# Will this change to a Trainium2 kernel pass its check?

The kernel runs 3 model parts in a row (wan, longf, mobilellm) on the 8 cores of one Trainium2 chip. It is written with Tile and Bass and kept as a source tree under src/, which a build step joins into one file. The check builds it, runs it in the instruction-level simulator with the race detector on, and compares the outputs with a reference. The source before the change passes.

## The change

~~~diff
--- a/src/longf/qkv.py
+++ b/src/longf/qkv.py
@@ -8,8 +8,8 @@
     kit.nc.gpsimd.memset(q[0:64, 1, :], 0.0)
 def over_rows(column, n=c.N):
     return column.unsqueeze(2).to_broadcast([128, column.shape[1], n])
-def gather(kit):
-    nc, x = kit.nc, kit.live["longf.x"]
+def gather(kit, x):
+    nc = kit.nc
     own = kit.sb("longf.x_own", [128, c.KT, c.N], BF16)
     nc.vector.tensor_copy(out=own[:], in_=x)
     kit.cross.gather("longf.x", [(kit.live["longf.xs"][:].rearrange("p r t i -> p r (t i)"),
--- a/src/schedule.py
+++ b/src/schedule.py
@@ -56,7 +56,6 @@
         kit.pid(engine)
     wan_mod.begin(kit)
     columns.begin(kit, "wan", [(f"wan.{n}", f"wan_{n}", t) for n, t in wan_plan.COLUMNS], nc.scalar)
-    kit.stream.run_ahead("wan.mod_in")
     wan_norm_in.begin(kit)
     kit.stream.run_ahead()
     consts.make(kit)
@@ -82,8 +81,10 @@
 def run(tc, ins, outs):
     kit = _open(tc, ins, outs)
     _begin(kit)
+    wan_mod.prepare(kit)
+    norms.tables(kit, kit.live["wan.silu"])
+    kit.in_order()
     wan_mod.first(kit)
-    norms.tables(kit, kit.live["wan.silu"])
     wan_norm_in.run(kit)
     columns.turn(kit, "wan")
     _begin_later(kit)
@@ -105,11 +106,9 @@
     wan_cross.run(kit)
     norm = wan_out.cross_attention(kit)
     kit.in_order()
-    wan_ffn.run(kit, norm)
+    wan_ffn.run(kit, norm, lambda y: longf_qkv.gather(kit, y[:, :longf_config.KT, wan_config.NEXT_FIRST:]))
     kit.in_order()
     norms.tables(kit)
-    kit.live["longf.x"] = kit.live["wan.y"][:, :longf_config.KT, wan_config.NEXT_FIRST:]
-    longf_qkv.gather(kit)
     longf_qkv.run(kit)
     kit.in_order()
     y0 = wan_emit.run(kit)
--- a/src/wan/ffn.py
+++ b/src/wan/ffn.py
@@ -21,7 +21,7 @@
     rows.ins = step.ins
     return hid
 SPEC = ffn.Spec("wan", c.KT, c.OWN, chunks(), _hidden, 4, "acc", resume=True, scale=lambda kit: kit.col["wan.gate2"])
-def run(kit, norm):
+def run(kit, norm, hand_on):
     nc, xT = kit.nc, kit.live["wan.xT"]
     h = kit.sb("wan.h2", [128, c.KT, c.OWN], BF16)
     with by_hand(kit):
@@ -30,10 +30,12 @@
     nc.vector.tensor_tensor(out=extra[:], in0=kit.col["wan.b_down"], in1=gate, op=ALU.mult)
     nc.gpsimd.tensor_tensor(out=xT[:], in0=xT[:], in1=extra[:].unsqueeze(2).to_broadcast([128, c.KT, c.OWN]), op=ALU.add)
     sums = ffn.run(kit, SPEC, h)
-    for t in range(c.KT):
-        nc.vector.scalar_tensor_tensor(out=xT[:, t, :], in0=sums[:, t, :], scalar=gate[:, t:t + 1], in1=xT[:, t, :],
-                                       op0=ALU.mult, op1=ALU.add)
     y, far = kit.sb("wan.y", [128, c.KT, c.OWN], BF16), kit.live["wan.ff_far"]
-    for t in (slice(0, 6), slice(6, 12)):
-        nc.vector.tensor_tensor(out=y[:, t], in0=far[:, t], in1=xT[:, t], op=ALU.add)
+    for half in (slice(0, 6), slice(6, 12)):
+        for t in range(half.start, half.stop):
+            nc.vector.scalar_tensor_tensor(out=xT[:, t, :], in0=sums[:, t, :], scalar=gate[:, t:t + 1], in1=xT[:, t, :],
+                                           op0=ALU.mult, op1=ALU.add)
+        nc.vector.tensor_tensor(out=y[:, half], in0=far[:, half], in1=xT[:, half], op=ALU.add)
+        if not half.start:
+            hand_on(y)
 
--- a/src/wan/mod.py
+++ b/src/wan/mod.py
@@ -17,7 +17,7 @@
     own = kit.sb("wan.mod_own", [128, 3], F32, turn)
     kit.nc.vector.tensor_copy(out=own[:], in_=ps[:])
     return own[:]
-def first(kit):
+def prepare(kit):
     nc, ident = kit.nc, kit.const["ident"]
     ps = kit.ps("small", [128, c.KT], BF16)
     nc.tensor.transpose(ps[:], kit.live["wan.cond"][:], ident[:c.KT, :c.KT])
@@ -29,10 +29,11 @@
     for i in (1, 4):
         at = bias[:, 12 * i:12 * i + 12]
         nc.vector.tensor_single_scalar(out=at, in_=at, scalar=1.0, op=ALU.add)
+def first(kit):
     all_ = kit.live["wan.mod_in"]
     kit.cross.gather("wan.mod_in", [(all_[:], _own(kit, 0, _product(kit, "mod_in", "small")))])
     flat = all_[:].rearrange("p r f -> p (r f)")
-    nc.vector.tensor_tensor(out=flat, in0=flat, in1=bias[:, :24], op=ALU.add)
+    kit.nc.vector.tensor_tensor(out=flat, in0=flat, in1=kit.live["wan.mod_bias"][:, :24], op=ALU.add)
     kit.col |= {"wan.shift1": flat[:, 0:12], "wan.gain1": flat[:, 12:24]}
 def rest(kit):
     all_, ps, pairs = kit.live["wan.mod_rest"], {}, []
~~~

## Review

The diff removes run_ahead("wan.mod_in") from src/schedule.py, moves norms.tables ahead of wan_mod.first, adds an in_order, and hands longf gather to wan_ffn. From those hunks, what order do _open, _begin and run give the calls around them, and where do in_order and run_ahead stand?

~~~text
$ cat -n src/schedule.py | sed -n '28,107p'
28	from src.mobilellm import ffn as mobile_ffn
29	from src.mobilellm import out_proj as mobile_out
30	from src.mobilellm import plan as mobile_plan
31	from src.mobilellm import qkv as mobile_qkv
32	RING_BYTES, LANES = 9 * 12288, 4
33	HOLDS = ("wan.mod_in", "wan.cq2", "mobilellm.q0", "longf.down0", "longf.down1", "mobilellm.gate0")
34	LIMIT = 207 * 1024
35	STAGES = ["begin", "wan.mod", "wan.norm", "wan.qkv", "wan.attend", "wan.mix", "wan.out", "wan.cross", "wan.cout",
36	          "wan.ffn", "longf.qkv", "wan.emit", "longf.attend", "longf.out", "longf.ffn", "mobilellm.norm", "mobilellm.qkv",
37	          "longf.emit", "mobilellm.attend", "mobilellm.out", "mobilellm.ffn", "mobilellm.emit", "end"]
38	def _loads():
39	    out = wan_plan.loads()
40	    at = [load.key for load in out].index("wan.down1") + 1
41	    return out[:at] + mobile_plan.early_loads() + out[at:] + longf_plan.loads() + mobile_plan.loads()
42	def _open(tc, ins, outs):
43	    kit = Kit(tc, tc.nc, {name: t[:] for name, t in ins.items()}, outs)
44	    bufs = [*consts.buffers(), *wan_plan.buffers(), *longf_plan.buffers(), *mobile_plan.buffers(), 
45	            *exchange.buffers(wan_plan.INBOX + wan_plan.INBOX_2 + longf_plan.INBOX + mobile_plan.INBOX)]
46	    bufs += columns.buffers("later", "wan.norm", "wan.out", "mobilellm.ffn")
47	    banks = wan_plan.BANKS | longf_plan.BANKS | mobile_plan.BANKS
48	    kit.arena = Arena(tc, STAGES, bufs, banks, RING_BYTES, LIMIT)
49	    kit.stream = Stream(kit, _loads(), RING_BYTES, LANES, HOLDS)
50	    kit.cross = Exchange(kit)
51	    kit.cross.open(wan_plan.INBOX, [], wan_plan.EXCHANGES)
52	    return kit
53	def _begin(kit):
54	    nc = kit.nc
55	    for engine in (nc.sync, nc.gpsimd):
56	        kit.pid(engine)
57	    wan_mod.begin(kit)
58	    columns.begin(kit, "wan", [(f"wan.{n}", f"wan_{n}", t) for n, t in wan_plan.COLUMNS], nc.scalar)
59	    kit.stream.run_ahead("wan.mod_in")
60	    wan_norm_in.begin(kit)
61	    kit.stream.run_ahead()
62	    consts.make(kit)
63	    positions.half(kit, "wan.half")
64	def _begin_later(kit):
65	    nc = kit.nc
66	    wan_cross_kv.begin(kit)
67	    wan_mix.begin(kit)
68	    later = [(f"longf.{n}", f"longf_{n}", t) for n, t in longf_plan.COLUMNS]
69	    later += [(f"mobilellm.{n}", f"mobilellm_{n}", t) for n, t in mobile_plan.COLUMNS]
70	    columns.begin(kit, "later", later, nc.gpsimd)
71	    columns.begin_pair(kit, "longf.pair_bias", ["longf_b_q", "longf_b_k", "longf_b_v"], longf_config.PAIRS, nc.gpsimd)
72	    positions.begin(kit, "mobilellm", mobile_config.SEGMENTS, 2)
73	    mobile_qkv.begin(kit)
74	def _prepare_later(kit):
75	    columns.turn(kit, "later")
76	    columns.turn_pair(kit, "longf.pair_bias", 3)
77	    longf_qkv.begin(kit)
78	    longf_attend.begin(kit)
79	    positions.causal_mask(kit, "mobilellm", 128)
80	    mobile_qkv.tables(kit)
81	    mobile_qkv.zeros(kit)
82	def run(tc, ins, outs):
83	    kit = _open(tc, ins, outs)
84	    _begin(kit)
85	    wan_mod.first(kit)
86	    norms.tables(kit, kit.live["wan.silu"])
87	    wan_norm_in.run(kit)
88	    columns.turn(kit, "wan")
89	    _begin_later(kit)
90	    turns, gaps = wan_cross_kv.steps(kit)
91	    wan_qkv.run(kit, turns)
92	    wan_attend.run(kit, gaps + wan_mod.rest(kit))
93	    kit.in_order()
94	    wan_mod.rest_arrived(kit)
95	    wan_mix.own_rows(kit)
96	    wan_mix.run(kit)
97	    kit.cross.open(wan_plan.INBOX_2 + longf_plan.INBOX + mobile_plan.INBOX,
98	                   wan_plan.STAGE + longf_plan.STAGE + mobile_plan.STAGE,
99	                   ["wan.h_swap", "wan.ff_swap", "longf.x", "wan.emit", "longf.mix", "mobilellm.kv",
100	                    "longf.emit", "mobilellm.h_swap", "mobilellm.ff_swap", "mobilellm.emit"])
101	    wan_cross_kv.scale(kit)
102	    wan_out.self_attention(kit)
103	    _prepare_later(kit)
104	    kit.in_order()
105	    wan_cross.run(kit)
106	    norm = wan_out.cross_attention(kit)
107	    kit.in_order()
~~~

src/schedule.py lines 53 to 63 put wan_mod.begin, columns.begin on nc.scalar, run_ahead("wan.mod_in") and run_ahead in that order; lines 85 to 88 follow. The diff splits first in src/wan/mod.py; which tiles, PSUM names and engines do begin, _product, _own and first use?

~~~text
$ cat -n src/wan/mod.py | sed -n '1,65p'
1	from functools import partial
2	from src.common import loads
3	from src.common.kit import ACT, ALU, BF16, F32
4	from src.common.matmul import chain
5	from src.wan import config as c
6	TILES = 6 * c.KT
7	def begin(kit):
8	    for name, source, n in (("wan.cond", kit.ins["wan_cond"][0], c.KT), ("wan.mod_bias_rows", kit.ins["wan_b_mod"], TILES)):
9	        rows = kit.sb(name, [n, 128], BF16)
10	        loads.start(kit, kit.nc.scalar, name, rows, [(rows[:], source.rearrange("(t p) -> t p", p=128))])
11	def _product(kit, key, group):
12	    w, ps, cond = kit.stream.take(f"wan.{key}"), kit.ps(group, [128, 3]), kit.live["wan.condT"]
13	    for j in range(3):
14	        chain(kit.nc, ps[:, j:j + 1], [(w[:, t, 128 * j:128 * j + 128], cond[:, t:t + 1]) for t in range(c.KT)])
15	    return ps
16	def _own(kit, turn, ps):
17	    own = kit.sb("wan.mod_own", [128, 3], F32, turn)
18	    kit.nc.vector.tensor_copy(out=own[:], in_=ps[:])
19	    return own[:]
20	def first(kit):
21	    nc, ident = kit.nc, kit.const["ident"]
22	    ps = kit.ps("small", [128, c.KT], BF16)
23	    nc.tensor.transpose(ps[:], kit.live["wan.cond"][:], ident[:c.KT, :c.KT])
24	    cond = kit.sb("wan.condT", [128, c.KT], BF16)
25	    kit.live["wan.silu"] = nc.scalar.activation(out=cond[:], in_=ps[:], func=ACT.Silu)
26	    ps, bias = kit.ps("small", [128, TILES], BF16), kit.sb("wan.mod_bias", [128, TILES], F32)
27	    nc.tensor.transpose(ps[:], kit.live["wan.mod_bias_rows"][:TILES, :], ident[:TILES, :TILES])
28	    nc.vector.tensor_copy(out=bias[:], in_=ps[:])
29	    for i in (1, 4):
30	        at = bias[:, 12 * i:12 * i + 12]
31	        nc.vector.tensor_single_scalar(out=at, in_=at, scalar=1.0, op=ALU.add)
32	    all_ = kit.live["wan.mod_in"]
33	    kit.cross.gather("wan.mod_in", [(all_[:], _own(kit, 0, _product(kit, "mod_in", "small")))])
34	    flat = all_[:].rearrange("p r f -> p (r f)")
35	    nc.vector.tensor_tensor(out=flat, in0=flat, in1=bias[:, :24], op=ALU.add)
36	    kit.col |= {"wan.shift1": flat[:, 0:12], "wan.gain1": flat[:, 12:24]}
37	def rest(kit):
38	    all_, ps, pairs = kit.live["wan.mod_rest"], {}, []
39	    def product(i):
40	        ps[i] = _product(kit, f"mod_rest{i}", "gap")
41	    def own(i):
42	        pairs.append((all_[:, i], _own(kit, i + 1, ps[i])))
43	        if i == 1:
44	            kit.cross.gather("wan.mod_rest", pairs)
45	    return [(partial(product, i), partial(own, i)) for i in range(2)]
46	def rest_arrived(kit):
47	    flat = kit.live["wan.mod_rest"][:].rearrange("p a r f -> p (a r f)")
48	    kit.nc.vector.tensor_tensor(out=flat, in0=flat, in1=kit.live["wan.mod_bias"][:, 24:], op=ALU.add)
49	    for i, name in enumerate(("gate1", "shift2", "gain2", "gate2")):
50	        kit.col[f"wan.{name}"] = flat[:, 12 * i:12 * i + 12]
~~~

src/wan/mod.py lines 20 to 36 take three PSUM tiles of group "small" (lines 22, 26 and, through _product, 33), besides wan.condT, wan.mod_bias and wan.mod_own. The hazards are shared bytes, the copy source longf.x, PSUM banks and queue order. Where does src/ name run_ahead, in_order, tables, longf.x, wan.y and wan.mod tiles of the diff?

~~~text
$ grep -rnE 'run_ahead|def in_order|in_order\(|def tables|longf\.x\b|longf\.xs|longf\.x_own|wan\.y"|wan\.xT"|wan\.ff_far|wan\.mod_in|wan\.mod_bias|wan\.silu|by_hand' src
src/wan/mix.py:14:    nc, x, xT = kit.nc, kit.live["wan.xown"], kit.sb("wan.xT", [128, c.KT, c.OWN], F32)
src/wan/cross.py:5:from src.common.pipeline import by_hand, skewed
src/wan/cross.py:12:    with by_hand(kit):
src/wan/plan.py:14:    out = [my_columns("wan.mod_in", "wan_w_mod", c.KT, 0, 384)]
src/wan/plan.py:23:INBOX = [("wan.mod_in", [128, 8, 3], F32, "begin", "wan.norm"), ("wan.mod_rest", [128, 2, 8, 3], F32, "begin", "wan.emit"),
src/wan/plan.py:28:EXCHANGES = ["wan.mod_in", "wan.mod_rest", "wan.ckv", "wan.ssq_k", "wan.ssq_q", "wan.swap_k", "wan.swap_v", "wan.mix"]
src/wan/plan.py:37:        Buf("wan.mod_bias_rows", 256, "begin", "wan.mod"), Buf("wan.mod_bias", 288, "wan.mod", "wan.out"),
src/wan/plan.py:57:        Buf("wan.xT", 2 * tile, "wan.mix", "wan.emit"), Buf("wan.xb", tile, "wan.out", "wan.cross"),
src/wan/plan.py:65:        Buf("wan.y", tile, "wan.ffn", "longf.out"), Buf("wan.yrow", 3072, "wan.emit", "mobilellm.norm"),
src/wan/mod.py:8:    for name, source, n in (("wan.cond", kit.ins["wan_cond"][0], c.KT), ("wan.mod_bias_rows", kit.ins["wan_b_mod"], TILES)):
src/wan/mod.py:25:    kit.live["wan.silu"] = nc.scalar.activation(out=cond[:], in_=ps[:], func=ACT.Silu)
src/wan/mod.py:26:    ps, bias = kit.ps("small", [128, TILES], BF16), kit.sb("wan.mod_bias", [128, TILES], F32)
src/wan/mod.py:27:    nc.tensor.transpose(ps[:], kit.live["wan.mod_bias_rows"][:TILES, :], ident[:TILES, :TILES])
src/wan/mod.py:32:    all_ = kit.live["wan.mod_in"]
src/wan/mod.py:33:    kit.cross.gather("wan.mod_in", [(all_[:], _own(kit, 0, _product(kit, "mod_in", "small")))])
src/wan/mod.py:48:    kit.nc.vector.tensor_tensor(out=flat, in0=flat, in1=kit.live["wan.mod_bias"][:, 24:], op=ALU.add)
src/wan/ffn.py:4:from src.common.pipeline import Section, by_hand
src/wan/ffn.py:25:    nc, xT = kit.nc, kit.live["wan.xT"]
src/wan/ffn.py:27:    with by_hand(kit):
src/wan/ffn.py:36:    y, far = kit.sb("wan.y", [128, c.KT, c.OWN], BF16), kit.live["wan.ff_far"]
src/wan/out_proj.py:4:from src.common.pipeline import by_hand
src/wan/out_proj.py:7:    with by_hand(kit):
src/wan/out_proj.py:17:    nc, mixes, xT = kit.nc, kit.live["wan.mixes"], kit.live["wan.xT"]
src/wan/out_proj.py:31:    nc, mix, xT, bias = kit.nc, kit.live["wan.cmix"], kit.live["wan.xT"], kit.col["wan.b_co"]
src/wan/qkv.py:5:from src.common.pipeline import by_hand, skewed
src/wan/qkv.py:74:    with by_hand(kit):
src/wan/emit.py:4:    rows = emit.turn_back(kit, "wan.yrow", kit.live["wan.y"], c.KT, c.OWN)
src/mobilellm/qkv.py:5:from src.common.pipeline import by_hand
src/mobilellm/qkv.py:18:def tables(kit):
src/mobilellm/qkv.py:50:    with by_hand(kit):
src/schedule.py:33:HOLDS = ("wan.mod_in", "wan.cq2", "mobilellm.q0", "longf.down0", "longf.down1", "mobilellm.gate0")
src/schedule.py:59:    kit.stream.run_ahead("wan.mod_in")
src/schedule.py:61:    kit.stream.run_ahead()
src/schedule.py:86:    norms.tables(kit, kit.live["wan.silu"])
src/schedule.py:93:    kit.in_order()
src/schedule.py:99:                   ["wan.h_swap", "wan.ff_swap", "longf.x", "wan.emit", "longf.mix", "mobilellm.kv",
src/schedule.py:104:    kit.in_order()
src/schedule.py:107:    kit.in_order()
src/schedule.py:109:    kit.in_order()
src/schedule.py:111:    kit.live["longf.x"] = kit.live["wan.y"][:, :longf_config.KT, wan_config.NEXT_FIRST:]
(70 lines in all)
~~~

The list gave buffers in src/wan/plan.py: line 23 for wan.mod_in, 37 for wan.mod_bias_rows and wan.mod_bias, 65 for wan.y; definitions of run_ahead and in_order fell beyond the 40 lines. Which sizes, stages and loads does that file give these tiles?

~~~text
$ cat -n src/wan/plan.py | sed -n '10,80p'
10	def chunks():
11	    widths = [min(128, c.FF_HERE - at) for at in range(0, c.FF_HERE, 128)]
12	    return [widths[i:i + c.FF_CHUNK] for i in range(0, len(widths), c.FF_CHUNK)]
13	def loads():
14	    out = [my_columns("wan.mod_in", "wan_w_mod", c.KT, 0, 384)]
15	    out += [rows(f"wan.{n}", f"wan_w_{n}", 0, c.KT, 0, 384) for n in ("k", "q", "v", "ck", "cv")]
16	    out += [my_columns(f"wan.mod_rest{i}", "wan_w_mod", c.KT, 3072 * (i + 1), 384) for i in range(2)]
17	    out += [rows(f"wan.{n}{i}", f"wan_w_{n}", 0, c.KT, 512 * i, 512) for n in ("o", "cq", "co") for i in range(3)]
18	    for i, widths in enumerate(chunks()):
19	        t = c.FF_CHUNK * i
20	        out.append(rows(f"wan.up{i}", "wan_w_up", 0, c.KT, 128 * t, sum(widths)))
21	        out.append(rows(f"wan.down{i}", "wan_w_down", t, len(widths), 0, c.D, widths[-1]))
22	    return out
23	INBOX = [("wan.mod_in", [128, 8, 3], F32, "begin", "wan.norm"), ("wan.mod_rest", [128, 2, 8, 3], F32, "begin", "wan.emit"),
24	         ("wan.ck", [128, 8, 3, 128], BF16, "begin", "wan.cross"),
25	         ("wan.cv", [128, 8, 384], BF16, "begin", "wan.cross"), ("wan.ck_ssqs", [128, 4, 2, 128], F32, "begin", "wan.out"),
26	         ("wan.ssqs_k", [128, 8, 4], F32, "begin", "wan.qkv"), ("wan.ssqs_q", [128, 8, 4], F32, "begin", "wan.attend"), ("wan.kT_far", [128, 3, 512], BF16, "begin", "wan.attend"),
27	         ("wan.v_far", [128, 4, 384], BF16, "begin", "wan.attend"), ("wan.mixes", [128, 8, 3, 64], BF16, "begin", "wan.out")]
28	EXCHANGES = ["wan.mod_in", "wan.mod_rest", "wan.ckv", "wan.ssq_k", "wan.ssq_q", "wan.swap_k", "wan.swap_v", "wan.mix"]
29	STAGE = [("wan.stage", [8, c.OWN, c.D])]
30	INBOX_2 = [(f"wan.{n}_far", [128, c.KT, c.OWN], BF16, "wan.out", "wan.ffn") for n in ("h", "ff")]
31	def buffers():
32	    tile = 2 * c.KT * 128
33	    out = columns.buffers("wan", "begin", "begin", "wan.emit")
34	    out += [
35	        Buf("wan.cond", 256, "begin", "wan.mod"), Buf("wan.condT", 32, "wan.mod", "wan.attend"),
36	        Buf("wan.mod_own", 12, "wan.mod", "wan.attend", 3),
37	        Buf("wan.mod_bias_rows", 256, "begin", "wan.mod"), Buf("wan.mod_bias", 288, "wan.mod", "wan.out"),
38	        Buf("wan.mem", 3072, "wan.norm", "wan.qkv"), Buf("wan.memT", tile, "wan.qkv", "wan.attend"),
39	        Buf("wan.ck_own", 768, "wan.qkv", "wan.mix"), Buf("wan.cv_own", 768, "wan.qkv", "wan.mix"),
40	        Buf("wan.ck_sq", 256, "wan.attend", "wan.attend", 3), Buf("wan.ck_ssq", 512, "wan.attend", "wan.mix"),
41	        Buf("wan.ck_gain", 12, "wan.qkv", "wan.attend"),
42	        Buf("wan.ck_rstd", 1024, "wan.mix", "wan.cross"),
43	        Buf("wan.xrow", 3072, "begin", "wan.norm", 4), Buf("wan.xhat", 3072, "wan.norm", "wan.norm", 2),
44	        Buf("wan.bn", 96, "wan.norm", "wan.norm", 4), Buf("wan.hT", 4 * tile, "wan.norm", "wan.qkv"),
45	        Buf("wan.trig_rows", 512, "begin", "wan.norm", 2), Buf("wan.trig_twice", 1024, "wan.norm", "wan.norm", 2),
46	        Buf("wan.cos", 1024, "wan.norm", "wan.qkv"), Buf("wan.sin", 1024, "wan.norm", "wan.qkv"),
47	        Buf("wan.pre", 1024, "wan.qkv", "wan.qkv", 3), Buf("wan.sq", 1024, "wan.qkv", "wan.qkv", 3),
48	        Buf("wan.rope.a", 2048, "wan.qkv", "wan.qkv", 2), Buf("wan.rope.b", 2048, "wan.qkv", "wan.qkv", 2),
49	        Buf("wan.qT", 3072, "wan.qkv", "wan.attend"), Buf("wan.kT", 3072, "wan.qkv", "wan.attend"),
50	        Buf("wan.v", 3072, "wan.qkv", "wan.attend"), Buf("wan.ssq_k", 16, "wan.qkv", "wan.attend"), Buf("wan.ssq_q", 16, "wan.qkv", "wan.attend"),
51	        Buf("wan.half", 4, "begin", "wan.attend"),
52	        Buf("wan.ssq_sum", 48, "wan.qkv", "wan.attend", 2),
53	        Buf("wan.rstd_k", 16, "wan.qkv", "wan.qkv"), Buf("wan.rstd_q", 16, "wan.attend", "wan.attend"), Buf("wan.diag", 512, "wan.qkv", "wan.qkv", 2),
54	        Buf("wan.small", 16, "wan.attend", "wan.attend", 4), Buf("wan.p", 2048, "wan.attend", "wan.attend", 3),
55	        Buf("wan.pT", 8192, "wan.attend", "wan.attend", 2), Buf("wan.mix", 3072, "wan.attend", "wan.mix"),
56	        Buf("wan.xown", 3072, "wan.norm", "wan.mix"), Buf("wan.bias_o", 48, "wan.mix", "wan.out"),
57	        Buf("wan.xT", 2 * tile, "wan.mix", "wan.emit"), Buf("wan.xb", tile, "wan.out", "wan.cross"),
58	        Buf("wan.cqT", tile, "wan.cross", "wan.cross"), Buf("wan.cq_sq", tile, "wan.cross", "wan.cross"),
59	        Buf("wan.cq_rstd", 4, "wan.cross", "wan.cross"),
60	        Buf("wan.cs.small", 16, "wan.cross", "wan.cross", 4), Buf("wan.cp", 1024, "wan.cross", "wan.cross", 3),
61	        Buf("wan.cpT", 1024, "wan.cross", "wan.cross", 3), Buf("wan.cmix", tile, "wan.cross", "wan.cout"),
62	        Buf("wan.h2", tile, "wan.ffn", "wan.ffn"), Buf("wan.hid_own", 1024, "wan.ffn", "wan.ffn", 3), Buf("wan.hid_far", 1024, "wan.ffn", "wan.ffn", 3),
63	        Buf("wan.ff_out", 2 * c.KT * c.OWN, "wan.ffn", "wan.emit"),
64	        Buf("wan.bias_down", 48, "wan.ffn", "wan.ffn"),
65	        Buf("wan.y", tile, "wan.ffn", "longf.out"), Buf("wan.yrow", 3072, "wan.emit", "mobilellm.norm"),
66	    ]
67	    return out + norms.buffers("wan.n2", c.KT, c.OWN, "wan.cout", "wan.ffn")
~~~

src/wan/plan.py line 33 gives columns.buffers("wan") stages begin, begin and wan.emit, while columns.turn in src/schedule.py line 88 now follows wan_mod.first and in_order. Which row and column buffers do columns.buffers, begin and turn place, with what stages and PSUM group?

~~~text
$ cat -n src/common/columns.py | sed -n '1,60p'
1	import concourse.bass as bass
2	from src.common import loads
3	from src.common.arena import Buf
4	from src.common.kit import BF16, F32
5	def buffers(name, first, turned, last):
6	    return [Buf(f"{name}.rows", 256, first, turned), Buf(f"{name}.cols", 512, turned, last)]
7	def begin(kit, name, vectors, engine):
8	    rows, at, moves = kit.sb(f"{name}.rows", [128, 128], BF16), 0, []
9	    if any(kit.ins[source].shape[0] % 128 for _, source, _ in vectors):
10	        kit.nc.vector.memset(rows[:], 0.0)
11	    for _, source, n in vectors:
12	        vector, full = kit.ins[source], kit.ins[source].shape[0] // 128
13	        moves.append((rows[at:at + full, :], vector[:128 * full].rearrange("(t p) -> t p", p=128)))
14	        if full < n:
15	            moves.append((rows[at + full:at + n, :vector.shape[0] - 128 * full], vector[128 * full:].unsqueeze(0)))
16	        at += n
17	    loads.start(kit, engine, f"{name}.rows", rows, moves)
18	    kit.live[f"{name}.vectors"] = vectors
19	def turn(kit, name):
20	    vectors, at = kit.live[f"{name}.vectors"], 0
21	    cols = kit.sb(f"{name}.cols", [128, 128], F32)
22	    for key, _, n in vectors:
23	        kit.col[key] = cols[:, at:at + n]
24	        at += n
25	    turn_rows(kit, kit.live[f"{name}.rows"], cols, at)
26	def turn_rows(kit, rows, cols, count):
27	    ps = kit.ps("small", [128, count], BF16)
28	    kit.nc.tensor.transpose(ps[:], rows[:count, :], kit.const["ident"][:count, :count])
29	    kit.nc.vector.tensor_copy(out=cols[:, :count], in_=ps[:])
30	def begin_pair(kit, name, sources, pairs, engine):
31	    rows, at = kit.sb(f"{name}_rows", [128, 128], BF16), bass.ds(kit.pid(engine) % pairs * 128, 128)
32	    loads.start(kit, engine, name, rows, [(rows[i:i + 1, :], kit.ins[s][at].unsqueeze(0)) for i, s in enumerate(sources)])
33	def turn_pair(kit, name, count):
34	    turn_rows(kit, kit.live[f"{name}_rows"], kit.sb(name, [128, count], F32), count)
~~~

src/common/columns.py line 6 places wan.rows with first and last stage begin, though turn reads it later; turn_rows also takes PSUM "small". Line 3 names src/common/arena.py. How does the arena place buffers that share bytes?

~~~text
$ cat -n src/common/arena.py | sed -n '1,80p'
1	from contextlib import ExitStack
2	from dataclasses import dataclass
3	import concourse.bass as bass
4	from src.common.kit import F32
5	BANK = 2048
6	GRAIN = 32
7	@dataclass(frozen=True)
8	class Buf:
9	    name: str
10	    bytes: int
11	    first: str
12	    last: str
13	    copies: int = 1
14	    @property
15	    def slot(self):
16	        return -(-self.bytes // GRAIN) * GRAIN
17	def place(stages, bufs, base):
18	    at = {name: i for i, name in enumerate(stages)}
19	    done, out = [], {}
20	    for b in sorted(bufs, key=lambda b: (at[b.first], -b.slot * b.copies)):
21	        lo, hi, size = at[b.first], at[b.last], b.slot * b.copies
22	        assert lo <= hi, b
23	        busy = sorted((o, o + n) for o, n, x, y in done if not (y < lo or hi < x))
24	        spot = base
25	        for start, end in busy:
26	            if spot + size <= start:
27	                break
28	            spot = max(spot, end)
29	        done.append((spot, size, lo, hi))
30	        out[b.name] = spot
31	    return out, max(o + n for o, n, _, _ in done)
32	class Arena:
33	    def __init__(self, tc, stages, bufs, banks, ring_bytes, limit):
34	        self.bufs = {b.name: b for b in bufs}
35	        assert len(self.bufs) == len(bufs), "two buffers of one name"
36	        self.at, top = place(stages, bufs, ring_bytes)
37	        assert top <= limit, f"the plan needs {top} bytes per partition, {limit} are there"
38	        self.top, self.banks, self.turns = top, banks, dict.fromkeys(banks, 0)
39	        self.stack = ExitStack()
40	        self.sbuf = self.stack.enter_context(tc.tile_pool(name="arena", bufs=1))
41	        self.psum = self.stack.enter_context(tc.tile_pool(name="banks", bufs=1, space=bass.MemoryType.PSUM))
42	        self.count = 0
43	    def close(self):
44	        self.stack.close()
45	    def _name(self, name):
46	        self.count += 1
47	        return f"{name.replace('.', '_')}_{self.count}"
48	    def sb(self, name, shape, dtype, turn=0):
49	        b = self.bufs[name]
50	        return self.raw(name, shape, dtype, self.at[name] + turn % b.copies * b.slot, b.bytes)
51	    def raw(self, name, shape, dtype, offset, room):
52	        size = (4 if dtype == F32 else 2)
53	        for n in shape[1:]:
54	            size *= n
55	        assert size <= room, f"{name}: {size} bytes do not fit into {room}"
56	        name = self._name(name)
57	        return self.sbuf.tile(list(shape), dtype, offset=offset, name=name, tag=name)
58	    def ps(self, group, shape, dtype=F32):
59	        size = (4 if dtype == F32 else 2)
60	        for n in shape[1:]:
61	            size *= n
62	        run = -(-size // BANK)
63	        ring = self.banks[group]
64	        turn = self.turns[group]
65	        if turn % len(ring) + run > len(ring):
66	            turn += len(ring) - turn % len(ring)
67	        first = ring[turn % len(ring)]
68	        self.turns[group] = turn + run
69	        name = self._name("ps_" + group)
70	        return self.psum.tile(list(shape), dtype, offset=first * BANK, name=name, tag=name)
~~~

src/common/arena.py lines 17 to 31 place by declared stages and size, so a tile taken before its stage can share bytes: hand_on takes longf.x_own while wan.ff_far is still to be read. arena.py line 4 names src/common/kit.py: what do its sb, in_order and pid do for order?

~~~text
$ cat -n src/common/kit.py | sed -n '1,75p'
1	from dataclasses import dataclass, field
2	from typing import Any
3	from concourse import mybir
4	BF16 = mybir.dt.bfloat16
5	F32 = mybir.dt.float32
6	ACT = mybir.ActivationFunctionType
7	ALU = mybir.AluOpType
8	AX = mybir.AxisListType
9	@dataclass
10	class Kit:
11	    tc: Any
12	    nc: Any
13	    ins: dict
14	    outs: list
15	    arena: Any = None
16	    stream: Any = None
17	    cross: Any = None
18	    const: dict = field(default_factory=dict)
19	    col: dict = field(default_factory=dict)
20	    live: dict = field(default_factory=dict)
21	    pids: dict = field(default_factory=dict)
22	    def sb(self, name, shape, dtype, turn=0):
23	        self.live[name] = self.arena.sb(name, shape, dtype, turn)
24	        return self.live[name]
25	    def pid(self, engine):
26	        if engine.engine not in self.pids:
27	            self.pids[engine.engine] = engine.partition_id()
28	        return self.pids[engine.engine]
29	    def in_order(self):
30	        self.tc.no_sync_barrier()
31	    def ps(self, group, shape, dtype=F32):
32	        return self.arena.ps(group, shape, dtype)
~~~

kit.py lines 22 to 32 show that in_order is tc.no_sync_barrier, that ps passes to the arena, and that sb does so too and keeps the tile in kit.live. The stage of longf.x_own against wan.ffn and the config sizes are open. Which buffers touch longf.qkv or longf.x, and what are KT, NEXT_FIRST, OWN, BANKS and the hold code?

~~~text
$ grep -rnE '"longf\.(x|xs|x_own|qkv)"|longf\.x|^(KT|D|OWN|N|NEXT_FIRST|D, .*|.*KT.*|.*NEXT_FIRST.*) = |BANKS = |"wan\.ffn", "(longf|wan\.emit)|holds|def (take|run_ahead|tables|open|gather)|"wan\.cout", "wan\.ffn"' src
src/wan/config.py:1:D = 1536
src/wan/config.py:2:KT = D // 128
src/wan/config.py:14:OWN = 2 * MINE
src/wan/config.py:15:NEXT_FIRST = 48
src/wan/plan.py:8:BANKS = {"mm": (0, 1, 2), "tr": (3, 4), "st": (5,), "small": (6, 7), "xt": (0, 1, 2, 3, 4, 5), "sc": (0, 1, 2, 3),
src/wan/plan.py:63:        Buf("wan.ff_out", 2 * c.KT * c.OWN, "wan.ffn", "wan.emit"),
src/wan/plan.py:65:        Buf("wan.y", tile, "wan.ffn", "longf.out"), Buf("wan.yrow", 3072, "wan.emit", "mobilellm.norm"),
src/wan/plan.py:67:    return out + norms.buffers("wan.n2", c.KT, c.OWN, "wan.cout", "wan.ffn")
src/mobilellm/config.py:1:D = 1152
src/mobilellm/config.py:2:KT = D // 128
src/mobilellm/config.py:12:N = 64
src/mobilellm/plan.py:7:BANKS = {"bmm": (0, 1, 2), "bsc": (0, 1, 2, 3), "btp": (4, 5), "bmix": (6, 7), "bacc": (4, 5, 6, 7), "bup": (0, 1, 2, 3)}
src/mobilellm/qkv.py:18:def tables(kit):
src/schedule.py:36:          "wan.ffn", "longf.qkv", "wan.emit", "longf.attend", "longf.out", "longf.ffn", "mobilellm.norm", "mobilellm.qkv",
src/schedule.py:99:                   ["wan.h_swap", "wan.ff_swap", "longf.x", "wan.emit", "longf.mix", "mobilellm.kv",
src/schedule.py:111:    kit.live["longf.x"] = kit.live["wan.y"][:, :longf_config.KT, wan_config.NEXT_FIRST:]
src/common/stream.py:38:    def __init__(self, kit, loads, ring_bytes, lanes, holds):
src/common/stream.py:43:        self.holds = [self.index[key] for key in holds] + [len(loads)]
src/common/stream.py:77:    def run_ahead(self, most=None):
src/common/stream.py:78:        end = self.holds[0] + 1 if most is None else self.index[most] + 1
src/common/stream.py:83:        self.holds.pop(0)
src/common/stream.py:86:    def take(self, key, keep=False):
src/common/exchange.py:20:    def open(self, inbox, stages, names):
src/common/exchange.py:39:    def gather(self, name, pairs, pattern=REPEAT):
src/common/norms.py:11:def tables(kit, after=None):
src/longf/config.py:1:D = 768
src/longf/config.py:2:KT = D // 128
src/longf/config.py:12:N = 80
src/longf/config.py:13:NEXT_FIRST = 16
src/longf/plan.py:7:BANKS = {"lmm": (0, 1, 2), "lqkv": (0, 1, 2, 3), "lsc": (0, 1), "ltp": (2, 3), "lmix": (4, 5, 6, 7), "lacc": (6, 7),
src/longf/plan.py:12:    out = [pair_columns("longf.qkv", ["longf_w_q", "longf_w_k", "longf_w_v"], c.KT, c.PAIRS),
src/longf/plan.py:18:INBOX = [("longf.xs", [128, 8, c.KT, c.N], BF16, "wan.out", "longf.qkv"), ("longf.mixes", [128, 8, c.N], BF16, "wan.out", "longf.out")]
src/longf/plan.py:25:        Buf("longf.x_own", tile, "longf.qkv", "longf.out"),
src/longf/plan.py:26:        Buf("longf.k", 2 * c.ROWS, "longf.qkv", "longf.attend"), Buf("longf.vT", 2 * c.ROWS, "longf.qkv", "longf.qkv"),
src/longf/plan.py:27:        Buf("longf.v", 2 * c.ROWS, "longf.qkv", "longf.attend"),
src/longf/plan.py:30:        Buf("longf.res", 2 * tile, "longf.qkv", "longf.ffn"), Buf("longf.x1", tile, "longf.out", "longf.ffn"),
src/longf/ffn.py:27:    nc, x1, res = kit.nc, kit.live["longf.x1"], kit.live["longf.res"]
src/longf/out_proj.py:12:    x1 = kit.sb("longf.x1", [128, c.KT, c.N], BF16)
src/longf/qkv.py:11:def gather(kit):
src/longf/qkv.py:12:    nc, x = kit.nc, kit.live["longf.x"]
(44 lines in all)
~~~

longf.x_own starts at longf.qkv (src/longf/plan.py line 25); its overlap with wan.ff_far stays open. Nearer: prepare takes wan.condT and wan.mod_bias before in_order, columns.turn reads wan.rows after it. Which buffers in src/ start at begin or wan.mod, and which end at begin, leaving a hole?

~~~text
$ grep -rnE '"begin"|, "wan\.mod",|"wan\.mod"\)|def buffers|columns\.buffers|exchange\.buffers|return .*Buf\(' src
src/wan/plan.py:23:INBOX = [("wan.mod_in", [128, 8, 3], F32, "begin", "wan.norm"), ("wan.mod_rest", [128, 2, 8, 3], F32, "begin", "wan.emit"),
src/wan/plan.py:24:         ("wan.ck", [128, 8, 3, 128], BF16, "begin", "wan.cross"),
src/wan/plan.py:25:         ("wan.cv", [128, 8, 384], BF16, "begin", "wan.cross"), ("wan.ck_ssqs", [128, 4, 2, 128], F32, "begin", "wan.out"),
src/wan/plan.py:26:         ("wan.ssqs_k", [128, 8, 4], F32, "begin", "wan.qkv"), ("wan.ssqs_q", [128, 8, 4], F32, "begin", "wan.attend"), ("wan.kT_far", [128, 3, 512], BF16, "begin", "wan.attend"),
src/wan/plan.py:27:         ("wan.v_far", [128, 4, 384], BF16, "begin", "wan.attend"), ("wan.mixes", [128, 8, 3, 64], BF16, "begin", "wan.out")]
src/wan/plan.py:31:def buffers():
src/wan/plan.py:33:    out = columns.buffers("wan", "begin", "begin", "wan.emit")
src/wan/plan.py:35:        Buf("wan.cond", 256, "begin", "wan.mod"), Buf("wan.condT", 32, "wan.mod", "wan.attend"),
src/wan/plan.py:36:        Buf("wan.mod_own", 12, "wan.mod", "wan.attend", 3),
src/wan/plan.py:37:        Buf("wan.mod_bias_rows", 256, "begin", "wan.mod"), Buf("wan.mod_bias", 288, "wan.mod", "wan.out"),
src/wan/plan.py:43:        Buf("wan.xrow", 3072, "begin", "wan.norm", 4), Buf("wan.xhat", 3072, "wan.norm", "wan.norm", 2),
src/wan/plan.py:45:        Buf("wan.trig_rows", 512, "begin", "wan.norm", 2), Buf("wan.trig_twice", 1024, "wan.norm", "wan.norm", 2),
src/wan/plan.py:51:        Buf("wan.half", 4, "begin", "wan.attend"),
src/mobilellm/plan.py:32:def buffers():
src/mobilellm/plan.py:34:    return [Buf(f"mobilellm.w_{n}", 2 * c.KT * 384, "wan.cout", "mobilellm.qkv") for n in EARLY] + [
src/schedule.py:35:STAGES = ["begin", "wan.mod", "wan.norm", "wan.qkv", "wan.attend", "wan.mix", "wan.out", "wan.cross", "wan.cout",
src/schedule.py:45:            *exchange.buffers(wan_plan.INBOX + wan_plan.INBOX_2 + longf_plan.INBOX + mobile_plan.INBOX)]
src/schedule.py:46:    bufs += columns.buffers("later", "wan.norm", "wan.out", "mobilellm.ffn")
src/common/consts.py:3:FIRST, LAST = "begin", "end"
src/common/consts.py:5:def buffers():
src/common/consts.py:7:    return [Buf(f"const.{n}", b, FIRST, LAST) for n, b in sizes.items()]
src/common/columns.py:5:def buffers(name, first, turned, last):
src/common/columns.py:6:    return [Buf(f"{name}.rows", 256, first, turned), Buf(f"{name}.cols", 512, turned, last)]
src/common/exchange.py:9:def buffers(inbox):
src/common/norms.py:6:def buffers(name, tiles, n, first, last):
src/common/norms.py:7:    return [Buf(f"{name}.xb", 2 * tiles * n, first, last), Buf(f"{name}.c", 4 * tiles * n, first, last),
src/longf/plan.py:20:def buffers():
~~~

That list gives wan.rows as the one begin-to-begin buffer, a 256-byte hole; by arena.py sorting mod_bias (288) does not fit, mod_own takes 0 to 96, condT 96 to 128. Both lie on wan.rows, unread until turn. What do the docs say of no_sync_barrier, release and overlapping tiles?

~~~text
$ grep -rnE 'no_sync_barrier|overlap.*(tile|release|offset)|(tile|release|offset).*overlap|program order|[Dd]eadlock' docs
(library or docs, not printed)
~~~

The docs search pointed to docs/trainium-docs/programming-models/02-tile.md, lines 48 and 62, on hand-placed tiles that overlap and on a refused compile with a deadlock. Does the rule make the write of wan.condT wait for a read of wan.rows that is written later in the source?

~~~text
$ cat -n docs/trainium-docs/programming-models/02-tile.md | sed -n '44,72p'
(library or docs, not printed)
~~~

It does: by 02-tile.md line 48 a tile placed with offset= (arena.py line 57) holds its first write until the tiles written before it on those bytes were last used, so wan.condT waits for the transpose of wan.rows in turn. Does the library let that transpose, behind no_sync_barrier, be scheduled before the activation in front of it?

~~~text
$ grep -rnE 'def no_sync_barrier|no_sync_barrier.*(order|before|after|sched|engine)|NoSyncBarrier|(order|before|after|sched|engine).*no_sync_barrier' lib/concourse
(library or docs, not printed)
~~~

lib/concourse/tile_rust.pyi lines 823 to 824 declare no_sync_barrier, but the lines shown do not say whether a later transpose may be scheduled in front of it; that it may not is likely, from the name in_order. Does the check on the changed kernel end in a deadlock?

## Verdict

1. The change puts wan.condT and wan.mod_bias (prepare) before kit.in_order() and columns.turn after it. Before, no in_order stood between _begin and line 93 of src/schedule.py.
2. src/common/columns.py line 6 and src/wan/plan.py line 33 give wan.rows (256 bytes) the stage begin only; the grep shows no other begin-only buffer, so its bytes are the hole free at wan.mod.
3. arena.py line 20 sorts by first stage, then by falling size: wan.mod_bias (288) does not fit; wan.mod_own (3 slots of 32 = 96) takes 0 to 96; wan.condT (32) takes 96 to 128 of wan.rows.
4. 02-tile.md line 48: a tile placed with offset= holds its first write until the tiles written before it on those bytes were last used. The activation at src/wan/mod.py line 25 therefore waits for the transpose at columns.py line 28. Before, the scheduler could likely pull that transpose forward; now the barrier (kit.py line 30) likely forbids it, while the activation must come before the barrier. That is a cycle. The exact barrier rule was not read.
5. wan.mod_own also lies on wan.rows, but its write and turn both follow the barrier, so they likely can still be reordered.
6. Open: longf.x_own (stage longf.qkv) may lie on wan.ff_far, still read after hand_on; stream holds without run_ahead("wan.mod_in"); other users of longf.x. None was read through; the cycle in step 4 weighs most and comes first.

Forecast: deadlock.

## The check

~~~text
tile_stack_wan_longf_mobilellm.py: 45 modules, 1862 lines
E   concourse.bass_interp.DeadlockException: Deadlock detected!
E   Tile wan_condT_30_225 (needed by I-226, InstActivation from src/wan/mod.py:25) is waiting for a slot of tag 'wan_condT_30' (without tag= or offset=, a tile's tag is its name) of pool 'arena' (bufs=1); live tiles on the bytes of that tag's free slots: wan_rows_13_127.
E   If tiles on the same bytes must be live at the same time, give one of them other bytes, for example with offset= or a larger ring window.
Core 0 deadlocked waiting for tile slot wan_condT_30_225 (space=SB, bytes=4096, tag=Some("wan_condT_30_arena_95")) in I-226
(cores stuck: [0]; every core's waits and its program are in check.log)
1 failed
~~~

## Finding the cause

The answer is yes: wan_condT_30 waits at the build for wan_rows_13, whose reader is columns.turn behind in_order. A cure may put the turn in front of prepare, where the PSUM "small" ring order matters. Which lines in src/ take "small" tiles, and which call columns.turn?

~~~text
$ grep -rnE '"small"|columns\.turn|norms\.tables|turn_rows|kit\.in_order' src
src/wan/norm_in.py:23:        ps, out = kit.ps("small", [128, c.HALF], BF16), kit.sb(f"wan.{name}", [128, c.HALF], BF16)
src/wan/plan.py:8:BANKS = {"mm": (0, 1, 2), "tr": (3, 4), "st": (5,), "small": (6, 7), "xt": (0, 1, 2, 3, 4, 5), "sc": (0, 1, 2, 3),
src/wan/mod.py:22:    ps = kit.ps("small", [128, c.KT], BF16)
src/wan/mod.py:26:    ps, bias = kit.ps("small", [128, TILES], BF16), kit.sb("wan.mod_bias", [128, TILES], F32)
src/wan/mod.py:34:    kit.cross.gather("wan.mod_in", [(all_[:], _own(kit, 0, _product(kit, "mod_in", "small")))])
src/schedule.py:74:    columns.turn(kit, "later")
src/schedule.py:75:    columns.turn_pair(kit, "longf.pair_bias", 3)
src/schedule.py:85:    norms.tables(kit, kit.live["wan.silu"])
src/schedule.py:86:    kit.in_order()
src/schedule.py:89:    columns.turn(kit, "wan")
src/schedule.py:94:    kit.in_order()
src/schedule.py:105:    kit.in_order()
src/schedule.py:108:    kit.in_order()
src/schedule.py:110:    kit.in_order()
src/schedule.py:111:    norms.tables(kit)
src/schedule.py:113:    kit.in_order()
src/schedule.py:117:    kit.in_order()
src/schedule.py:119:    kit.in_order()
src/schedule.py:121:    kit.in_order()
src/schedule.py:125:    kit.in_order()
src/schedule.py:130:    kit.in_order()
src/schedule.py:132:    kit.in_order()
src/schedule.py:134:    kit.in_order()
src/common/columns.py:25:    turn_rows(kit, kit.live[f"{name}.rows"], cols, at)
src/common/columns.py:26:def turn_rows(kit, rows, cols, count):
src/common/columns.py:27:    ps = kit.ps("small", [128, count], BF16)
src/common/columns.py:34:    turn_rows(kit, kit.live[f"{name}_rows"], kit.sb(name, [128, count], F32), count)
src/longf/ffn.py:29:    kit.in_order()
src/longf/ffn.py:30:    norms.tables(kit)
~~~

The message names the activation at src/wan/mod.py line 25, and the change moved norms.tables in front of in_order too. From that hunk: what does tables in src/common/norms.py do with its after argument, and does it touch PSUM or the arena?

~~~text
$ cat -n src/common/norms.py | sed -n '1,40p'
1	from contextlib import nullcontext
2	from src.common.arena import Buf
3	from src.common.kit import ACT, ALU, BF16, F32
4	from src.common.matmul import part
5	from src.common.pipeline import by_hand
6	def buffers(name, tiles, n, first, last):
7	    return [Buf(f"{name}.xb", 2 * tiles * n, first, last), Buf(f"{name}.c", 4 * tiles * n, first, last),
8	            Buf(f"{name}.mean", 4 * n, first, last), Buf(f"{name}.rstd", 4 * n, first, last)]
9	def _over(column, tiles, n):
10	    return column.unsqueeze(1).to_broadcast([128, tiles, n])
11	def tables(kit, after=None):
12	    with kit.tc.issue_after(after.ins) if after else nullcontext():
13	        kit.nc.scalar.preload_act_table_set("natural_log_exp_and_others")
14	def inverse_root(kit, out, ps, width, eps):
15	    nc = kit.nc
16	    nc.scalar.activation(out=out, in_=ps, func=ACT.Ln, bias=kit.const[f"eps{eps}"][:, 0:1], scale=1.0 / width)
17	    nc.scalar.activation(out=out, in_=out, func=ACT.Exp, scale=-0.5)
18	class Layer:
19	    def __init__(self, kit, name, x, tiles, n, group):
20	        self.kit, self.name, self.x, self.tiles, self.n = kit, name, x, tiles, n
21	        self.groups = [slice(t, t + group) for t in range(0, tiles, group)]
22	        self.xb, self.ps = kit.sb(f"{name}.xb", [128, tiles, n], BF16), kit.ps("st", [128, n])
23	    def round(self, g):
24	        self.kit.nc.scalar.copy(out=self.xb[:, self.groups[g]], in_=self.x[:, self.groups[g]])
25	    def add(self, g):
26	        self._sum(self.ps, g)
27	    def _sum(self, ps, g):
28	        for t in range(self.groups[g].start, self.groups[g].stop):
29	            part(self.kit.nc, ps[:], self.kit.const["ones"][:], self.xb[:, t, :], t == 0, t == self.tiles - 1)
30	    def finish(self, eps, gain, bias, outs):
31	        kit, nc, n, x, width = self.kit, self.kit.nc, self.n, self.x, 128 * self.tiles
32	        mean, rstd = kit.sb(f"{self.name}.mean", [128, n], F32), kit.sb(f"{self.name}.rstd", [128, n], F32)
33	        c, count = kit.sb(f"{self.name}.c", [128, self.tiles, n], F32), self.groups[0].stop
34	        nc.vector.tensor_single_scalar(out=mean[:], in_=self.ps[:], scalar=1.0 / width, op=ALU.mult)
35	        squares = kit.ps("st", [128, n])
36	        for g, at in enumerate(self.groups):
37	            nc.vector.tensor_tensor(out=c[:, at], in0=x[:, at], in1=_over(mean[:], count, n), op=ALU.subtract)
38	            nc.scalar.activation(out=self.xb[:, at], in_=c[:, at], func=ACT.Square)
39	            self._sum(squares, g)
40	        inverse_root(kit, rstd[:], squares[:], width, eps)
~~~

src/common/norms.py lines 11 to 13 show that tables preloads an activation table, under tc.issue_after when after is given, and takes no tile; the "small" list gives two tiles in prepare, one in first, others in norm_in and turn_rows. From columns.py line 17: does loads.start add waits that a turn in front of prepare would meet?

~~~text
$ cat -n src/common/loads.py | sed -n '1,40p'
1	def start(kit, engine, name, tile, moves):
2	    sem = kit.tc.alloc_semaphore(f"load_{name}".replace(".", "_"))
3	    with kit.tc.tile_critical(name=f"load_{name}", done={(sem, 16 * len(moves)): [tile]}):
4	        for out, source in moves:
5	            engine.dma_start(out=out, in_=source).then_inc(sem, 16)
~~~

src/common/loads.py lines 1 to 5 load wan.rows under one counted semaphore, with no wait that depends on later code. The removed run_ahead("wan.mod_in") stays open. Does src/common/stream.py, lines 77 to 86 in the earlier list, issue the same loads with run_ahead() alone?

~~~text
$ cat -n src/common/stream.py | sed -n '36,110p'
36	    return Load(key, (128, len(names), kts, 128), parts)
37	class Stream:
38	    def __init__(self, kit, loads, ring_bytes, lanes, holds):
39	        self.kit, self.loads, self.ring_bytes = kit, loads, ring_bytes
40	        self.index = {load.key: i for i, load in enumerate(loads)}
41	        self.begun, self.last, self.gate = 0, None, None
42	        self.order = [load.key for load in loads if not load.buffer]
43	        self.holds = [self.index[key] for key in holds] + [len(loads)]
44	        self.tiles, self.live, self.at = {}, {}, 0
45	        self.sems, self.lane = [kit.tc.alloc_semaphore(f"stream{i}") for i in range(lanes)], 0
46	    def has(self, key):
47	        return key in self.index
48	    def _place(self, i):
49	        if self.loads[i].buffer:
50	            return 0, 0
51	        size = 2
52	        for n in self.loads[i].shape[1:]:
53	            size *= n
54	        size = -(-size // 32) * 32
55	        at = self.at if self.at + size <= self.ring_bytes else 0
56	        if any(lo < at + size and at < hi for lo, hi in self.live.values()):
57	            return None
58	        return at, at + size
59	    def _start(self, i, lo, hi):
60	        load, kit, counts, nc, done = self.loads[i], self.kit, {}, self.kit.nc, {}
61	        if load.buffer:
62	            t = kit.sb(load.buffer, load.shape, BF16)
63	        else:
64	            t = kit.arena.raw(f"w_{load.key}", load.shape, BF16, lo, hi - lo)
65	            self.live[i], self.at = (lo, hi), hi
66	        with kit.tc.tile_critical(name=f"load_{load.key}", done=done):
67	            if self.gate is not None:
68	                after, self.gate = self.gate, None
69	                kit.tc.add_manual_dep(kit.tc.active_crit_inst, after, SYNC, reason="the stream's pause")
70	            for p, f, source in load.parts(kit):
71	                sem = self.sems[self.lane % len(self.sems)]
72	                self.lane += 1
73	                counts[sem] = counts.get(sem, 0) + 16
74	                nc.sync.dma_start(out=t[p, f], in_=source).then_inc(sem, 16)
75	            done.update({(sem, n): [t] for sem, n in counts.items()})
76	        self.tiles[i] = t
77	    def run_ahead(self, most=None):
78	        end = self.holds[0] + 1 if most is None else self.index[most] + 1
79	        while self.begun < min(end, len(self.loads)) and (place := self._place(self.begun)):
80	            self._start(self.begun, *place)
81	            self.begun += 1
82	    def resume(self, after):
83	        self.holds.pop(0)
84	        self.gate = after.name if hasattr(after, "name") else after.ins.name
85	        self.run_ahead()
86	    def take(self, key, keep=False):
87	        i = self.index[key]
88	        if not self.loads[i].buffer:
89	            assert key == self.order.pop(0), key
90	            if self.last is not None:
91	                self.free(self.last)
92	            self.last = None if keep else key
93	        self.run_ahead()
94	        assert i in self.tiles, f"{key} is needed while the stream is held"
95	        return self.tiles.pop(i)
96	    def free(self, key):
97	        self.live.pop(self.index[key])
98	        self.run_ahead()
~~~

src/common/stream.py lines 77 to 81 make run_ahead() stop at holds[0], which is wan.mod_in, so it issues the same load; resume pops the hold at line 83. From the "small" list: what do begin and run in src/wan/norm_in.py resume, place and queue around line 23?

~~~text
$ cat -n src/wan/norm_in.py | sed -n '1,60p'
1	import concourse.bass as bass
2	from src.common import loads
3	from src.common.kit import ALU, BF16, F32
4	from src.common.norms import affine, inverse_root
5	from src.wan import config as c
6	def begin(kit):
7	    nc = kit.nc
8	    half = kit.pid(nc.sync) % 2
9	    for t in range(c.HALF_TILES):
10	        x = kit.sb("wan.xrow", [128, c.D], BF16, t)
11	        kit.live[f"wan.xrow{t}"] = x
12	        loads.start(kit, nc.sync, f"wan.x{t}", x, [(x[:], kit.ins["wan_x"][bass.ds(half * c.HALF + 128 * t, 128), :])])
13	    for i, name in enumerate(("cos", "sin")):
14	        rows = kit.sb("wan.trig_rows", [128, c.HALF_TILES, 64], BF16, i)
15	        kit.live[f"wan.{name}_rows"] = rows
16	        loads.start(kit, nc.gpsimd, f"wan.{name}", rows, [(rows[:], kit.ins[f"wan_{name}"].rearrange("(t p) e -> p t e", p=128))])
17	def run(kit):
18	    nc, ident = kit.nc, kit.const["ident"]
19	    for i, name in enumerate(("cos", "sin")):
20	        twice = kit.sb("wan.trig_twice", [128, c.HALF_TILES, 64, 2], BF16, i)
21	        rows = kit.live[f"wan.{name}_rows"]
22	        nc.gpsimd.tensor_copy(out=twice[:], in_=rows[:].unsqueeze(3).to_broadcast([128, c.HALF_TILES, 64, 2]))
23	        ps, out = kit.ps("small", [128, c.HALF], BF16), kit.sb(f"wan.{name}", [128, c.HALF], BF16)
24	        for t in range(c.HALF_TILES):
25	            nc.tensor.transpose(ps[:, 128 * t:128 * t + 128], twice[:, t].rearrange("p e b -> p (e b)"), ident[:])
26	        nc.vector.tensor_copy(out=out[:], in_=ps[:])
27	    banks = [kit.ps("xt", [128, 2, c.HALF], BF16) for _ in range(c.KT // 2)]
28	    for t in range(c.HALF_TILES):
29	        x, bn = kit.live[f"wan.xrow{t}"], kit.sb("wan.bn", [128, 24], F32, t)
30	        for g in range(3):
31	            ins = nc.vector.bn_stats(out=bn[:, 6 * g:6 * g + 6], in_=x[:, 512 * g:512 * g + 512])
32	            if (t, g) == (2, 0):
33	                kit.stream.resume(ins)
34	        nc.vector.bn_aggr(out=bn[:, 18:20], in_=bn[:, 0:18].rearrange("p (g s) -> p g s", s=6))
35	        inverse_root(kit, bn[:, 20:21], bn[:, 19:20], 1.0, c.EPS)
36	        xhat = kit.sb("wan.xhat", [128, c.D], BF16, t)
37	        nc.vector.tensor_scalar(out=xhat[:], in0=x[:], scalar1=bn[:, 18:19], scalar2=bn[:, 20:21],
38	                                op0=ALU.subtract, op1=ALU.mult)
39	        for f in range(c.KT):
40	            nc.tensor.transpose(banks[f // 2][:, f % 2, 128 * t:128 * t + 128], xhat[:, 128 * f:128 * f + 128], ident[:])
41	    hT = kit.sb("wan.hT", [128, c.KT, c.HALF], BF16)
42	    gain, shift = kit.col["wan.gain1"], kit.col["wan.shift1"]
43	    for f in range(c.KT):
44	        affine(kit, f, hT[:, f, :], banks[f // 2][:, f % 2, :], gain[:, f:f + 1], shift[:, f:f + 1])
~~~

src/wan/norm_in.py takes two "small" tiles in run and resumes at bn_stats; nothing in begin depends on the columns. The "small" list put columns.turn at src/schedule.py line 89. How do lines 80 to 115 of the changed file read?

~~~text
$ cat -n src/schedule.py | sed -n '80,115p'
80	    mobile_qkv.zeros(kit)
81	def run(tc, ins, outs):
82	    kit = _open(tc, ins, outs)
83	    _begin(kit)
84	    wan_mod.prepare(kit)
85	    norms.tables(kit, kit.live["wan.silu"])
86	    kit.in_order()
87	    wan_mod.first(kit)
88	    wan_norm_in.run(kit)
89	    columns.turn(kit, "wan")
90	    _begin_later(kit)
91	    turns, gaps = wan_cross_kv.steps(kit)
92	    wan_qkv.run(kit, turns)
93	    wan_attend.run(kit, gaps + wan_mod.rest(kit))
94	    kit.in_order()
95	    wan_mod.rest_arrived(kit)
96	    wan_mix.own_rows(kit)
97	    wan_mix.run(kit)
98	    kit.cross.open(wan_plan.INBOX_2 + longf_plan.INBOX + mobile_plan.INBOX,
99	                   wan_plan.STAGE + longf_plan.STAGE + mobile_plan.STAGE,
100	                   ["wan.h_swap", "wan.ff_swap", "longf.x", "wan.emit", "longf.mix", "mobilellm.kv",
101	                    "longf.emit", "mobilellm.h_swap", "mobilellm.ff_swap", "mobilellm.emit"])
102	    wan_cross_kv.scale(kit)
103	    wan_out.self_attention(kit)
104	    _prepare_later(kit)
105	    kit.in_order()
106	    wan_cross.run(kit)
107	    norm = wan_out.cross_attention(kit)
108	    kit.in_order()
109	    wan_ffn.run(kit, norm, lambda y: longf_qkv.gather(kit, y[:, :longf_config.KT, wan_config.NEXT_FIRST:]))
110	    kit.in_order()
111	    norms.tables(kit)
112	    longf_qkv.run(kit)
113	    kit.in_order()
114	    y0 = wan_emit.run(kit)
115	    longf_attend.run(kit)
~~~

src/schedule.py lines 84 to 89 show prepare, tables, in_order, first, norm_in and then columns.turn, so the reader of wan.rows stands behind the barrier and the write of wan.condT before it. Does taking the turn in front of prepare let the build and the comparison pass?

The build stops at wan_condT_30, written by the activation at src/wan/mod.py line 25, which waits for the live tile wan_rows_13. src/common/columns.py line 6 and src/wan/plan.py line 33 give wan.rows the stage begin alone, so arena.py places wan.condT of stage wan.mod on its bytes (hole 0 to 256, wan.mod_own at 0 to 96, wan.condT at 96 to 128). The last use of wan.rows is the transpose at columns.py line 28, called from src/schedule.py line 89. The kit.in_order() that the change added at line 86 keeps that transpose behind the activation, which itself waits for it. Without that line the scheduler could likely take the transpose first. A turn right behind prepare would take a third "small" tile, on the first one's bank; in front of prepare it does not.

~~~diff
--- a/src/schedule.py
+++ b/src/schedule.py
@@ -81,12 +81,12 @@
 def run(tc, ins, outs):
     kit = _open(tc, ins, outs)
     _begin(kit)
+    columns.turn(kit, "wan")
     wan_mod.prepare(kit)
     norms.tables(kit, kit.live["wan.silu"])
     kit.in_order()
     wan_mod.first(kit)
     wan_norm_in.run(kit)
-    columns.turn(kit, "wan")
     _begin_later(kit)
     turns, gaps = wan_cross_kv.steps(kit)
     wan_qkv.run(kit, turns)
~~~

The deadlock on wan_condT_30 should be gone, since wan.rows has its last use before the barrier. The kernel likely passes; the remaining risk is that wan.ff_far shares bytes with longf.x_own, or that the longf.x gather in wan_ffn meets another order problem.

~~~text
tile_stack_wan_longf_mobilellm.py: 45 modules, 1862 lines
Relative error of output 0 in the simulator: 2.248e-03
Relative error of output 1 in the simulator: 4.395e-03
Relative error of output 2 in the simulator: 5.137e-03
1 passed
~~~

The fix was run again with one part left out at a time (lines of the changed kernel):
- src/schedule.py:84: needed; without it: E   KeyError: 'wan.g_ckn'
- src/schedule.py:89: needed; without it: E   concourse.bass_interp.DeadlockException: Deadlock detected!

## Why

The changed kernel deadlocks at the build. wan.rows has stage begin only (src/common/columns.py line 6, src/wan/plan.py line 33), and the message shows wan.condT on its bytes: the activation at src/wan/mod.py line 25 waits for wan_rows_13. The changed src/schedule.py put kit.in_order() between prepare, which holds that activation, and columns.turn, whose transpose reads wan.rows. Moving columns.turn in front of prepare made the check pass; leaving a second turn behind the barrier brought a deadlock back, though that printed line names no tile. No run takes out in_order alone, or tests the order of the "small" PSUM tiles alone. In these runs, wan.condT's write ahead of kit.in_order() with wan.rows's last read behind it failed, while having no in_order between the two held, with either one first in the source.

Read before the verdict: src/schedule.py:28-107, src/wan/mod.py:1-65, src/wan/plan.py:10-80, src/common/columns.py:1-60, src/common/arena.py:1-80, src/common/kit.py:1-75, docs/trainium-docs/programming-models/02-tile.md:44-72.
